# Will this change to a Trainium2 kernel pass its check?

The kernel runs 3 model parts in a row (aimv2, helium, llama1b) on the 8 cores of one Trainium2 chip. It is written with Tile and Bass and kept as a source tree under src/, which a build step joins into one file. The check builds it, runs it in the instruction-level simulator with the race detector on, and compares the outputs with a reference. The source before the change passes.

## The change

~~~diff
--- a/src/helium/loads.py
+++ b/src/helium/loads.py
@@ -6,15 +6,15 @@
     loads = []
     for w, at, n, name in ((wq, 0, HEADS * P, "q"), (wkv, 0, P, "k"), (wkv, PAIR * P, P, "v")):
         src = k.ins[f"helium_w_{name}"][first : first + 1024, :].rearrange("(p m u) c -> p m (u c)", p=P, u=PAIR)
-        loads.append((w, w[:, :, at : at + PAIR * n], src))
+        loads.append([(w, w[:, :, at + i : at + i + P], src[:, :, i : i + P]) for i in range(0, PAIR * n, P)])
     return loads
 def angles(k, b):
     return [(raw, raw[:], k.ins[name][:, :].rearrange("(p t) c -> p t c", p=P)) for raw, name in ((b.cosn, "helium_cos"), (b.sinn, "helium_sin"))]
 def load_front(k, b, after):
     low, high = rows(k, b, 0), rows(k, b, 1)
-    k.stream.load("load_helium", [*angles(k, b), low[0], high[0], *low[1:]], after=after)
+    k.stream.load("load_helium", [*angles(k, b), *low[0], *high[0], *low[1], *low[2]], after=after)
 def load_rest(k, b, after):
-    k.stream.load("load_helium_r", rows(k, b, 1)[1:], after=after)
+    k.stream.load("load_helium_r", sum(rows(k, b, 1)[1:], []), after=after)
 def load_back(k, b, after):
     src = k.ins["helium_w_o"][:, :].rearrange("(k p) c -> p k c", p=P)
     k.stream.load("load_helium_o", pieces(b.wo, b.wo[:], src, 8), after=after)
~~~

## Review

The diff splits the loads of rows() in src/helium/loads.py into P-wide column pieces and hands longer lists to k.stream.load. The question for this look: what do the lines around the hunk show of tile shapes, piece order and the functions that consume these lists?

~~~text
$ cat -n src/helium/loads.py | sed -n '1,40p'
1	from src.common.stream import pieces
2	from src.common.types import P
3	from src.helium.config import HEADS, PAIR
4	def rows(k, b, half):
5	    (wq, wkv), first = ((b.wq, b.wkv), 0) if half == 0 else ((b.tq, b.tkv), 1024)
6	    loads = []
7	    for w, at, n, name in ((wq, 0, HEADS * P, "q"), (wkv, 0, P, "k"), (wkv, PAIR * P, P, "v")):
8	        src = k.ins[f"helium_w_{name}"][first : first + 1024, :].rearrange("(p m u) c -> p m (u c)", p=P, u=PAIR)
9	        loads.append((w, w[:, :, at : at + PAIR * n], src))
10	    return loads
11	def angles(k, b):
12	    return [(raw, raw[:], k.ins[name][:, :].rearrange("(p t) c -> p t c", p=P)) for raw, name in ((b.cosn, "helium_cos"), (b.sinn, "helium_sin"))]
13	def load_front(k, b, after):
14	    low, high = rows(k, b, 0), rows(k, b, 1)
15	    k.stream.load("load_helium", [*angles(k, b), low[0], high[0], *low[1:]], after=after)
16	def load_rest(k, b, after):
17	    k.stream.load("load_helium_r", rows(k, b, 1)[1:], after=after)
18	def load_back(k, b, after):
19	    src = k.ins["helium_w_o"][:, :].rearrange("(k p) c -> p k c", p=P)
20	    k.stream.load("load_helium_o", pieces(b.wo, b.wo[:], src, 8), after=after)
~~~

The lines show that rows() returns three tuples and that k.stream.load takes the lists; consumers and shapes are not shown there. The import names src/common/stream.py. The question for this look: where are the load names, the stream object and the tiles wq, wkv, tq and tkv used across src/?

~~~text
$ grep -rnE 'load_helium|load_front|load_rest|load_back|Stream|\.stream\b|b\.(wq|wkv|tq|tkv)\b' src
src/aimv2/loads.py:10:    k.stream.load("load_gains", [gains.load(k, "entry"), gains.load(k, "first")], queue="scalar")
src/aimv2/loads.py:11:    k.stream.load("load_entry", rows + weights)
src/aimv2/loads.py:18:    k.stream.load("load_mlp", [
src/schedule.py:78:        (project, a, 3), (send_x1, a, 3), (send_mix, a, 0), (h_loads.load_front, b, [a.x1s[3]]), gain(act, a.wu, range(2, 4)), (warm, 7, 1),
src/schedule.py:81:        (turn, a, 1), (down, a, 1, dve, act), (send_down, a, 1), (h_loads.load_rest, b, [a.dns[1]]),
src/schedule.py:97:        (sq, a, b, 0, act), (h_loads.load_back, b, [a.zR[0]]), (l_loads.load_queries, c, [a.zR[0]]),
src/schedule.py:105:        (h_project.run, a, b, 0), (l_loads.load_front, c, [b.mixb[0]]), (l_enter.send, b, c), (l_qkv.tables, c, 4),
src/schedule.py:111:        (l_loads.load_cache, c, "k", [0, 1], [c.xR, a.ys[3]]), (l_loads.load_cache, c, "v", [0, 1], [c.xR]), (l_loads.load_back, c, [c.xR]), (l_enter.turn, c), (l_enter.gain, c),
src/common/core.py:4:from src.common.stream import Stream
src/common/core.py:12:        self.stream = Stream(tc)
src/common/stream.py:2:class Stream:
src/llama1b/loads.py:1:from src.common.stream import pieces
src/llama1b/loads.py:8:    k.stream.load("load_cache", [both[i] for i in halves], after=after)
src/llama1b/loads.py:12:    k.stream.load("load_llama1b", [(c.wq, c.wq[:], together(k.ins["llama1b_w_q"][:, :]))], after=after, cap=1024)
src/llama1b/loads.py:14:    k.stream.load("load_llama1b_a", [(c.angles, c.angles[:, i, :], k.ins[f"llama1b_{name}"][0:1, :]) for i, name in enumerate(("cos", "sin"))])
src/llama1b/loads.py:15:def load_front(k, c, after):
src/llama1b/loads.py:17:    k.stream.load("load_llama1b", loads, after=after, cap=512)
src/llama1b/loads.py:18:def load_back(k, c, after):
src/llama1b/loads.py:20:    k.stream.load("load_llama1b_o", pieces(c.wo, c.wo[:], src, 8), after=after)
src/helium/weights.py:6:    return b.wq[:, m, u * Q + h * P : u * Q + (h + 1) * P]
src/helium/weights.py:10:    return b.wkv[:, m, at : at + P]
src/helium/weights.py:12:    tensor = ((b.wq, b.wkv), (b.tq, b.tkv))[half][part]
src/helium/weights.py:26:    low, high = ((b.wq, b.tq), (b.wkv, b.tkv))[part]
src/helium/loads.py:1:from src.common.stream import pieces
src/helium/loads.py:5:    (wq, wkv), first = ((b.wq, b.wkv), 0) if half == 0 else ((b.tq, b.tkv), 1024)
src/helium/loads.py:13:def load_front(k, b, after):
src/helium/loads.py:15:    k.stream.load("load_helium", [*angles(k, b), low[0], high[0], *low[1:]], after=after)
src/helium/loads.py:16:def load_rest(k, b, after):
src/helium/loads.py:17:    k.stream.load("load_helium_r", rows(k, b, 1)[1:], after=after)
src/helium/loads.py:18:def load_back(k, b, after):
src/helium/loads.py:20:    k.stream.load("load_helium_o", pieces(b.wo, b.wo[:], src, 8), after=after)
src/helium/qkv.py:23:    k.pe.over(received, (b.wq, b.wkv)[part > 0], k.bank[RAW[t][part > 0]])
~~~

The grep shows class Stream in src/common/stream.py line 2, and src/schedule.py lines 78 and 81 as callers. The question for this look: how does Stream.load turn the list into transfers, which queue, semaphore and cap apply, and how does after order them?

~~~text
$ cat -n src/common/stream.py | sed -n '1,60p'
1	RING = 12
2	class Stream:
3	    def __init__(self, tc):
4	        self.tc, self.nc = tc, tc.nc
5	        self.ring = [tc.alloc_semaphore(f"load{i}") for i in range(RING)]
6	        self.next = 0
7	    def load(self, name, loads, queue="sync", after=(), cap=None):
8	        done, count, engine = {}, {}, getattr(self.nc, queue)
9	        with self.tc.tile_critical(name=name, done=done):
10	            if after:
11	                engine.keepalive_nop([engine.lower_ap(t[:]) for t in after])
12	                done[self.ring[self.next % RING], 16] = [t[:] for t in after]
13	            for tensor, dst, src in loads:
14	                i = self.next % RING
15	                self.next += 1
16	                count[i] = count.get(i, 0) + 16
17	                engine.dma_start(dst, src, **({"max_dma_last_dim": cap} if cap else {})).then_inc(self.ring[i], 16)
18	                done.setdefault((self.ring[i], count[i]), []).append(tensor[:])
19	def pieces(tensor, dst, src, step):
20	    n = dst.shape[1]
21	    return [(tensor, dst[:, i : min(i + step, n)], src[:, i : min(i + step, n)]) for i in range(0, n, step)]
~~~

Stream.load takes semaphores in turn from a ring of 12 with 16 per transfer and after as a keepalive on the engine; cap is a transfer argument. Hazards named: H1, a call of more than 12 transfers reuses a semaphore; H2, a longer sync list meets earlier or later ring users; H3, pieces may miss columns; H4, queue occupancy. The question from rows(): what are HEADS, PAIR and the tile shapes?

~~~text
$ grep -rnE '^ *(P|HEADS|PAIR|Q|HALF)\b.*=|"(wq|wkv|tq|tkv|cosn|sinn)"|\b(wq|wkv|tq|tkv|cosn|sinn)\b.*=|helium_w_|helium_cos' src
src/main.py:9:        spec[f"helium_w_{name}"] = by_column
src/aimv2/plan.py:24:HEADS = {
src/aimv2/qkv.py:5:Q, K, V, TABLE = AIMV2.q, AIMV2.k, AIMV2.v, AIMV2.table
src/common/types.py:8:P = 128
src/llama1b/plan.py:10:FRONT_A = {"wq": ([P, KT, HEADS * HEAD], BF16)}
src/llama1b/plan.py:11:FRONT_B = {"wkv": ([P, 2, KT, HEAD], BF16)}
src/llama1b/loads.py:12:    k.stream.load("load_llama1b", [(c.wq, c.wq[:], together(k.ins["llama1b_w_q"][:, :]))], after=after, cap=1024)
src/helium/config.py:4:PAIR = 2
src/helium/plan.py:6:    "wq": ([P, KT // PAIR, PAIR * HEADS * P], BF16),
src/helium/plan.py:7:    "wkv": ([P, KT // PAIR, PAIR * 2 * P], BF16),
src/helium/plan.py:8:    "tq": ([P, KT // PAIR, PAIR * HEADS * P], BF16),
src/helium/plan.py:9:    "tkv": ([P, KT // PAIR, PAIR * 2 * P], BF16),
src/helium/plan.py:13:    "cosn": ([P, TILES, 64], BF16),
src/helium/plan.py:14:    "sinn": ([P, TILES, 64], BF16),
src/helium/weights.py:3:Q = HEADS * P
src/helium/loads.py:5:    (wq, wkv), first = ((b.wq, b.wkv), 0) if half == 0 else ((b.tq, b.tkv), 1024)
src/helium/loads.py:8:        src = k.ins[f"helium_w_{name}"][first : first + 1024, :].rearrange("(p m u) c -> p m (u c)", p=P, u=PAIR)
src/helium/loads.py:12:    return [(raw, raw[:], k.ins[name][:, :].rearrange("(p t) c -> p t c", p=P)) for raw, name in ((b.cosn, "helium_cos"), (b.sinn, "helium_sin"))]
src/helium/loads.py:19:    src = k.ins["helium_w_o"][:, :].rearrange("(k p) c -> p k c", p=P)
src/helium/qkv.py:7:Q = HEADS * P
~~~

From the done argument in src/common/stream.py line 9, the question here: where does the library define tile_critical and process the semaphore and count pairs in done?

~~~text
$ grep -rnE 'tile_critical|done' lib/concourse
(library or docs, not printed)
~~~

PAIR is 2 and P is 128; HEADS of helium and KT were not shown as numbers. In the library, tile_rust.pyi lines 849 to 854 declare tile_critical with its done mapping. The question for this look: what may a done semaphore count, and what does the scheduler order when a semaphore serves several transfers or several bodies?

~~~text
$ cat -n lib/concourse/tile_rust.pyi | sed -n '846,920p'
(library or docs, not printed)
~~~

The count that H1 needs depends on HEADS, which src/helium/loads.py line 3 imports from src/helium/config.py, where the earlier grep shows PAIR at line 4. The question for this look: what number is HEADS, hence how many transfers does each call of load_front and load_rest issue?

~~~text
$ cat -n src/helium/config.py | sed -n '1,30p'
1	TOKENS, HEAD, HEADS = 384, 128, 2
2	TILES = TOKENS // 128
3	KT = 8
4	PAIR = 2
5	OUT = 256
6	OUT_KT = 16
7	EPS = 1e-06
8	SCALE = 0.088388348
9	GAIN = 0
10	STAT = 1
11	def z_tile(a, t):
12	    return a.zR[t], a.zR[t][:]
~~~

HEADS is 2, so rows() gives 4 pieces for q, 2 for k and 2 for v: load_front issues 2+4+4+2+2=14 transfers on 12 semaphores, load_rest 4. The stub showed no rule for done. The question for this look: what do docs say of several transfers on one semaphore, partial increments and done?

~~~text
$ grep -rnE 'done=|done\[|`done`|[Ss]emaphore race|16 (increments|engines|queues)|same semaphore|one semaphore|share a semaphore' docs
(library or docs, not printed)
~~~

The docs show that two transfers in flight on one semaphore can meet a lower wait early, in 05-dma-engines.md line 152; 02-tile.md lines 140 to 160 cover done. The question for this look, on H1 and H2: does Tile order sections that share a semaphore, and who must order transfers inside a body?

~~~text
$ cat -n docs/trainium-docs/programming-models/02-tile.md | sed -n '132,172p'
(library or docs, not printed)
~~~

The docs show that for a semaphore listed in done= Tile holds back a section's increments, those from other cores excepted, while the count of the section before it is still open (02-tile.md lines 157 and 174) but leaves transfers inside one body to the kernel (line 169). With 14 transfers, cosn and sinn wait for 16 while wkv pieces climb the same two semaphores to 32. The question for this look: who reads cosn and sinn, and who writes x1s?

~~~text
$ grep -rnE '\b(cosn|sinn|x1s)\b' src
src/aimv2/project.py:13:    k.dve.add(nc.vector.tensor_copy(p.x1s[t][:], out))
src/aimv2/project.py:14:    k.dve.over(p.x1s[t])
src/aimv2/project.py:18:    k.exchange.gather(p.x1R[t][:], p.x1s[t][:], "R p c -> S p R c")
src/aimv2/plan.py:38:    **per(TILES, "x1s", [P, P], BF16),
src/schedule.py:78:        (project, a, 3), (send_x1, a, 3), (send_mix, a, 0), (h_loads.load_front, b, [a.x1s[3]]), gain(act, a.wu, range(2, 4)), (warm, 7, 1),
src/helium/plan.py:13:    "cosn": ([P, TILES, 64], BF16),
src/helium/plan.py:14:    "sinn": ([P, TILES, 64], BF16),
src/helium/weights.py:34:    for i, raw in enumerate((b.cosn, b.sinn)):
src/helium/weights.py:38:    k.pool.over(b.cosn, b.sinn, b.twice)
src/helium/loads.py:12:    return [(raw, raw[:], k.ins[name][:, :].rearrange("(p t) c -> p t c", p=P)) for raw, name in ((b.cosn, "helium_cos"), (b.sinn, "helium_sin"))]
~~~

The grep for callers pointed to src/schedule.py lines 78, 81 and 97. The question for this look: which steps follow load_front and load_rest, and does any step before the angle readers wait for the wkv pieces?

~~~text
$ cat -n src/schedule.py | sed -n '70,108p'
70	        (scores, a, 1), (a_qkv.products_v, a, (6, 7)), (scores, a, 2), (scores, a, 3), (exponents, a, 1), (values, a),
71	        (queries, a, 0, 1), (scores, a, 0), (exponents, a, 2),
72	        (warm, 4, 2), (divide, a, 1), (weights, a, 1), (exponents, a, 3), (warm, 5, 2), (copy, a, 1, dve), (mix, a, 1), (send_mix, a, 1),
73	        (divide, a, 2), (weights, a, 2), (warm, 6, 1), (copy, a, 2, act), (exponents, a, 0), (mix, a, 2), (send_mix, a, 2),
74	        (divide, a, 3), (weights, a, 3), (warm, 5, 2), (copy, a, 3, dve), (mix, a, 3), (send_mix, a, 3),
75	        (divide, a, 0), gain(dve, a.wg, range(1)), (warm, 4, 1),
76	        (project, a, 1), (send_x1, a, 1), (weights, a, 0), (copy, a, 0, act), gain(dve, a.wg, range(1, 5)), (gains.turn, 4, 2), (mix, a, 0), (warm, 7, 3),
77	        (project, a, 2), (send_x1, a, 2), gain(dve, a.wg, range(5, 8)), gain(act, a.wu, range(2)),
78	        (project, a, 3), (send_x1, a, 3), (send_mix, a, 0), (h_loads.load_front, b, [a.x1s[3]]), gain(act, a.wu, range(2, 4)), (warm, 7, 1),
79	        (sq, a, 1, dve), gain(dve, a.wu, range(4, 8)),
80	        (up, a, 1, 0, range(4)), (sums, a, 1), (roots, a, 1), (up, a, 1, 0, range(4, 8)), (halve, a, 1), (activate, a, 1), (up, a, 1, 1), (multiply, a, 1), (warm, 7, 1),
81	        (turn, a, 1), (down, a, 1, dve, act), (send_down, a, 1), (h_loads.load_rest, b, [a.dns[1]]),
82	        (sq, a, 2, dve), (up, a, 2, 0), (h_weights.twice, b), (sums, a, 2), (roots, a, 2), scale(dve, 0, 0, range(4)), (halve, a, 2), (activate, a, 2),
83	        (up, a, 2, 1), (sq, a, 3, act), scale(dve, 0, 0, range(4, 8)), (multiply, a, 2), (h_weights.angles, b, (4, 5)), (warm, 2, 3), (turn, a, 2),
84	        scale(act, 1, 0, range(4)), (warm, 2, 4),
85	        (a_fold.run, a, 1), (a_fold.send, a, 1), scale(dve, 0, 1, range(8)), (project, a, 0), scale(act, 1, 0, range(4, 8)), (down, a, 2, act, act),
86	        (send_down, a, 2), (h_weights.add_up, b, 0), (up, a, 3, 0), (sums, a, 3), (roots, a, 3), scale(dve, 1, 1, range(8)),
87	        (h_weights.add_up, b, 1), (halve, a, 3), (activate, a, 3), (up, a, 3, 1), (send_x1, a, 0), (multiply, a, 3), (warm, 7, 1),
88	    ]
89	def helium(k, a, b, c):
90	    act, dve = k.act, k.dve
91	    scores, exponents, divide, weights, keys = h_att.scores, h_att.exponents, h_att.divide, h_att.weights, l_cache.steps(k, c)
92	    up, turn, down, send_down, fold, send_z = a_up.products, a_up.turn, a_down.run, a_down.send, a_fold.run, a_fold.send
93	    sq, products, sums, roots, rounded, spread = h_norm.squares, h_qkv.products, h_norm.sums, h_norm.roots, h_qkv.rounded, h_norm.spread
94	    swap, values, table, rotate = h_qkv.swap, h_qkv.values, h_norm.table, h_qkv.rotate
95	    mix = lambda t, h: [(h_att.mix, b, t, h), (h_att.send, b, t, h)]
96	    return [
97	        (sq, a, b, 0, act), (h_loads.load_back, b, [a.zR[0]]), (l_loads.load_queries, c, [a.zR[0]]),
98	        (products, a, b, 0, 0), (rounded, b, 0, 0), (sums, b, 0), (roots, b, 0), (products, a, b, 0, 1), (swap, b, 0, 0),
99	        (products, a, b, 0, 2), (rounded, b, 0, 1), (rotate, b, 0, 0), (swap, b, 0, 1), (values, b, 0), (spread, b, 0), (table, b, 0), (rotate, b, 0, 1),
100	        (warm, 4, 4),
101	        (scores, b, 0, 0), (scores, b, 0, 1), (exponents, b, 0, 0), (exponents, b, 0, 1), (warm, 5, 5),
102	        (divide, b, 0, 0), (divide, b, 0, 1), (weights, b, 0, 0, dve), (weights, b, 0, 1, act), (warm, 5, 1), *mix(0, 0), *mix(0, 1), (fold, a, 2), (send_z, a, 2), (turn, a, 3),
103	        (down, a, 3, dve, act), (a_up.squares, a, 0, act), (up, a, 0, 0), (a_up.sums, a, 0), (a_up.roots, a, 0), (a_up.halve, a, 0), (a_up.activate, a, 0),
104	        (send_down, a, 3),
105	        (h_project.run, a, b, 0), (l_loads.load_front, c, [b.mixb[0]]), (l_enter.send, b, c), (l_qkv.tables, c, 4),
106	        (sq, a, b, 1, dve), (products, a, b, 1, 0), (rounded, b, 1, 0), (sums, b, 1), (roots, b, 1),
107	        (products, a, b, 1, 1), (swap, b, 1, 0), (products, a, b, 1, 2), (rounded, b, 1, 1), (rotate, b, 1, 0), (swap, b, 1, 1), (values, b, 1),
108	        (spread, b, 1), (table, b, 1), (rotate, b, 1, 1), (fold, a, 3), (send_z, a, 3),
~~~

The greps show that src/helium/weights.py lines 34 to 38 read cosn and sinn, and schedule.py line 83 places h_weights.angles before some scale steps. Whether an earlier step waits for wkv is not shown. The question for this look: which engine reads the angle tiles, and which engines first touch wkv?

~~~text
$ cat -n src/helium/weights.py | sed -n '1,50p'
1	from src.common.types import ACT, ALU, P
2	from src.helium.config import GAIN, HEADS, KT, PAIR, TILES
3	Q = HEADS * P
4	def queries(b, j, h):
5	    m, u = divmod(j, PAIR)
6	    return b.wq[:, m, u * Q + h * P : u * Q + (h + 1) * P]
7	def key_or_value(b, j, which):
8	    m, u = divmod(j, PAIR)
9	    at = (which * PAIR + u) * P
10	    return b.wkv[:, m, at : at + P]
11	def scale(k, b, lane, half, part, tiles):
12	    tensor = ((b.wq, b.wkv), (b.tq, b.tkv))[half][part]
13	    k.take(lane, "gains2")
14	    for i in tiles:
15	        m, u = divmod(i, PAIR)
16	        gain = GAIN + 2 * i + half
17	        g = k.consts.gains2[:, gain : gain + 1]
18	        w = tensor[:, m, :].rearrange("p (s u c) -> p s u c", s=2, u=PAIR)[:, :, u, :] if part else tensor[:, m, u * Q : (u + 1) * Q]
19	        if lane is k.act:
20	            n = lane.add(k.nc.scalar.activation(w, w, ACT.Copy, scale=g))
21	        else:
22	            n = lane.add(k.nc.vector.tensor_scalar(w, w, g, None, ALU.mult))
23	        b.at["scaled", half, part, i] = n
24	    lane.over(tensor)
25	def add_up(k, b, part):
26	    low, high = ((b.wq, b.tq), (b.wkv, b.tkv))[part]
27	    for m in range(KT // PAIR):
28	        k.dve.wait(*(b.at.get(("scaled", half, part, PAIR * m + u)) for half in range(2) for u in range(PAIR)))
29	        n = k.dve.add(k.nc.vector.tensor_tensor(low[:, m, :], low[:, m, :], high[:, m, :], ALU.add))
30	        for u in range(PAIR):
31	            b.at["added", part, PAIR * m + u] = n
32	    k.dve.over(low, high)
33	def twice(k, b):
34	    for i, raw in enumerate((b.cosn, b.sinn)):
35	        for s in range(2):
36	            n = k.pool.add(k.nc.gpsimd.tensor_copy(b.twice[:, i, :, :, s], raw[:]))
37	    b.at["twice"] = n
38	    k.pool.over(b.cosn, b.sinn, b.twice)
39	def angles(k, b, numbers):
40	    nc = k.nc
41	    k.pe.wait(b.at["twice"])
42	    for i, number in enumerate(numbers):
43	        bank = k.bank[number]
44	        k.take(k.pe, number)
45	        for t in range(TILES):
46	            source = b.twice[:, i, t, :, :].rearrange("p i s -> p (i s)")
47	            inst = nc.tensor.matmul(bank[:, t : TILES * P : TILES], source, k.consts.ident[:], start=t == 0, stop=t == TILES - 1)
48	        n = k.pe.add(inst)
49	        k.pe.over(b.twice)
50	        k.act.wait(n)
~~~

The lines show GpSimd reading cosn and sinn in twice at weights.py lines 34 to 36, and wkv first met in scale on ACT or DVE. In load_front, cosn and v piece 0 share one semaphore, sinn and v piece 1 the next, with no wait in the body between them. The question for the check: is the wait for 16 reported as reachable by the later transfer's increments?

## Verdict

1. With HEADS = 2, PAIR = 2, P = 128 (src/helium/config.py 1 and 4, src/common/types.py 8), rows() gives 4 + 2 + 2 pieces. load_front goes from 2+1+1+2 = 6 transfers to 2+4+4+2+2 = 14, load_rest from 2 to 4.
2. Columns: steps of 128 over 512 and 256, applied alike to destination and source, cover the same bytes without overlap. H3 is closed.
3. Across sections, Tile makes an increment of a semaphore listed in done= wait for the full count of the section before it, unless it comes from another core (02-tile.md 157, 174). Stream.load lists each ring semaphore that it uses, so the moved ring positions are ordered. These waits are for loads already issued, so a deadlock is unlikely, though not every later user of the ring was read.
4. Inside one section the kernel itself must order transfers (02-tile.md 169). RING is 12 (stream.py 1) and lines 13 to 18 contain no wait. Formerly 6 transfers used 6 semaphores.
5. Now transfer 13, the first v piece, reuses the semaphore of transfer 1 (cosn), and transfer 14 that of sinn. On these two semaphores the keys are 16 for cosn and sinn, 32 for the v pieces of wkv.
6. GpSimd reads cosn and sinn in twice (weights.py 34-36), so Tile's wait there is for 16 counted from the section's entry. Increments of transfers 13 and 14 may arrive while 1 and 2 are incomplete, and 05-dma-engines.md 152 says that such a wait can pass early.
7. This risk weighs most and nothing read closes it: a semaphore race.

Forecast: semaphore race.

## The check

~~~text
tile_stack_aimv2_helium_llama1b.py: 45 modules, 1744 lines
E   concourse.bass_interp.WorkerRaceCondition: Worker process crashed during simulation: 1 (exit code 1), 2 (exit code 1), 3 (exit code 1), 4 (exit code 1), 5 (exit code 1), 6 (exit code 1), 7 (exit code 1), 8 (exit code 1)
E   Worker 1 raised bass_rust.SemaphoreRace: SP (I-937) increments semaphore 114:load9 from 32 to 48 and is not ordered after Pool (I-5636)'s wait for it >= 32, which can be met by SP (I-925) (incremented it to 32) and also by this update: on hardware the wait may pass after either.
E   (The other workers' errors are in this exception's `raised`, and on stderr.)
1 failed
~~~

## Finding the cause

The check answered the question with yes: load9 can meet the Pool wait for 32 through I-937, twelve instruction numbers after I-925. The question for this look: do the other workers name the same semaphore and instructions, or any second kind of error?

~~~text
$ grep -rnE 'SemaphoreRace|RaceCondition|increments semaphore|[Ww]arning' check.log
29:bass_rust.SemaphoreRace: SP (I-937) increments semaphore 114:load9 from 32 to 48 and is not ordered after Pool (I-5636)'s wait for it >= 32, which can be met by SP (I-925) (incremented it to 32) and also by this update: on hardware the wait may pass after either.
43:bass_rust.SemaphoreRace: SP (I-937) increments semaphore 114:load9 from 32 to 48 and is not ordered after Pool (I-5636)'s wait for it >= 32, which can be met by SP (I-925) (incremented it to 32) and also by this update: on hardware the wait may pass after either.
57:bass_rust.SemaphoreRace: SP (I-937) increments semaphore 114:load9 from 32 to 48 and is not ordered after Pool (I-5636)'s wait for it >= 32, which can be met by SP (I-925) (incremented it to 32) and also by this update: on hardware the wait may pass after either.
71:bass_rust.SemaphoreRace: SP (I-937) increments semaphore 114:load9 from 32 to 48 and is not ordered after Pool (I-5636)'s wait for it >= 32, which can be met by SP (I-925) (incremented it to 32) and also by this update: on hardware the wait may pass after either.
85:bass_rust.SemaphoreRace: Pool (I-5636) waits for semaphore $114 load9 >= 32, which can be met by SP (I-925) (incremented it to 32) and also by SP (I-937) (incremented it to 48): on hardware the wait may pass after either.
99:bass_rust.SemaphoreRace: SP (I-937) increments semaphore 114:load9 from 32 to 48 and is not ordered after Pool (I-5636)'s wait for it >= 32, which can be met by SP (I-925) (incremented it to 32) and also by this update: on hardware the wait may pass after either.
113:bass_rust.SemaphoreRace: SP (I-937) increments semaphore 114:load9 from 32 to 48 and is not ordered after Pool (I-5636)'s wait for it >= 32, which can be met by SP (I-925) (incremented it to 32) and also by this update: on hardware the wait may pass after either.
127:bass_rust.SemaphoreRace: SP (I-937) increments semaphore 114:load9 from 32 to 48 and is not ordered after Pool (I-5636)'s wait for it >= 32, which can be met by SP (I-925) (incremented it to 32) and also by this update: on hardware the wait may pass after either.
141:E   concourse.bass_interp.WorkerRaceCondition: Worker process crashed during simulation: 1 (exit code 1), 2 (exit code 1), 3 (exit code 1), 4 (exit code 1), 5 (exit code 1), 6 (exit code 1), 7 (exit code 1), 8 (exit code 1)
142:E   Worker 1 raised bass_rust.SemaphoreRace: SP (I-937) increments semaphore 114:load9 from 32 to 48 and is not ordered after Pool (I-5636)'s wait for it >= 32, which can be met by SP (I-925) (incremented it to 32) and also by this update: on hardware the wait may pass after either.
~~~

The log shows the same pair on every printed race line, SP I-925 and I-937 against the Pool wait I-5636 on load9, and no other kind of race. The question for this run: does closing the section after ten transfers, so that the wkv pieces form a section of their own, order the second increment of load9 after the count of the first?

The message names load9: SP I-925 raises it from 16 to 32, I-937 from 32 to 48, and Pool I-5636 waits for 32. I-925 is likely the cosn load, the first transfer of load_front, and I-937 the first v piece, the thirteenth; the Pool wait is likely that of twice (weights.py 34-36). The new lines 9 and 15 of src/helium/loads.py turn 6 transfers into 2+4+4+2+2 = 14, while RING is 12 (stream.py 1). Both transfers stand in one section, where stream.py 13 to 18 adds no wait and the order of the transfers against each other is left to the kernel (02-tile.md 169). The partial increments of the later one can therefore meet the wait for the earlier one. Between sections Tile makes this core's increments of a semaphore listed in done= wait for the previous section's complete count, and two sections of 10 and 4 transfers stay within the ring.

~~~diff
--- a/src/helium/loads.py
+++ b/src/helium/loads.py
@@ -12,7 +12,8 @@
     return [(raw, raw[:], k.ins[name][:, :].rearrange("(p t) c -> p t c", p=P)) for raw, name in ((b.cosn, "helium_cos"), (b.sinn, "helium_sin"))]
 def load_front(k, b, after):
     low, high = rows(k, b, 0), rows(k, b, 1)
-    k.stream.load("load_helium", [*angles(k, b), *low[0], *high[0], *low[1], *low[2]], after=after)
+    k.stream.load("load_helium", [*angles(k, b), *low[0], *high[0]], after=after)
+    k.stream.load("load_helium_l", [*low[1], *low[2]])
 def load_rest(k, b, after):
     k.stream.load("load_helium_r", sum(rows(k, b, 1)[1:], []), after=after)
 def load_back(k, b, after):
~~~

The check likely passes: no section of load_front then uses a semaphore twice, and the increments of the v pieces wait until cosn and sinn have landed. The remaining risk is a queue order that blocks, since SP now waits there, but those loads are already issued.

~~~text
tile_stack_aimv2_helium_llama1b.py: 45 modules, 1745 lines
Relative error of output 0 in the simulator: 3.684e-03
Relative error of output 1 in the simulator: 6.046e-03
Relative error of output 2 in the simulator: 7.658e-03
1 passed
~~~

## Why

The changed load_front in src/helium/loads.py put 2+4+4+2+2 = 14 transfers into one Stream.load section, while src/common/stream.py takes semaphores in turn from a ring of 12 and puts no wait between transfers. Transfers 13 and 14, the v pieces of wkv, thus reused the semaphores of cosn and sinn. The check raised SemaphoreRace on load9: the Pool wait for 32 could be met by SP I-925 and also by SP I-937. The message names no tile; that these are the cosn load, the first v piece and the wait of twice is inferred from counts and order. Splitting load_front into sections of 10 and 4 transfers passed. In these runs load_front failed where one section took a ring semaphore twice, and held where each of its sections took a ring semaphore at most once.

Read before the verdict: src/helium/loads.py:1-40, src/common/stream.py:1-60, lib/concourse/tile_rust.pyi:846-920, src/helium/config.py:1-30, docs/trainium-docs/programming-models/02-tile.md:132-172, src/schedule.py:70-108, src/helium/weights.py:1-50.
